# Will this change to a Trainium2 kernel pass its check?

The kernel runs 3 model parts in a row (fnetb, mingru, cerebras) on the 8 cores of one Trainium2 chip. It is written with Tile and Bass and kept as a source tree under src/, which a build step joins into one file. The check builds it, runs it in the instruction-level simulator with the race detector on, and compares the outputs with a reference. The source before the change passes.

## The change

~~~diff
--- a/src/cerebras/mix.py
+++ b/src/cerebras/mix.py
@@ -26,6 +26,7 @@
     waits(c.POOL, [c.links.sent.now, c.links.lent.now])
     wait(c.POOL, *c.links.ends.now)
     wait(c.POOL, c.dve, mixed)
+    c.links.probe()
     c.links.gather(c.links.mix, mem["all_mix"][:], mem["mix_t"][:], settle=False)
     c.holds(c.pool, mem["mix_t"], mem["all_mix"])
 
--- a/src/cerebras/out.py
+++ b/src/cerebras/out.py
@@ -7,7 +7,9 @@
     wait(c.PE, c.pool, c.sliced)
     c.PE.matmul(out, lhsT=mem["ident"][:], rhs=mem["x_slice"][:], start=True, stop=False)
     c.PE.matmul(out, lhsT=mem["ones"][:], rhs=mem["o_bias"][:], start=False, stop=False)
-    warm(c, 40)
+    for r in range(8):
+        wait(c.ACT, c.links.probes[r], 1)
+        wait(c.PE, c.links.probes[7 - r], 1)
     wait(c.PE, *c.links.mix.now)
     for head in range(12):
         g, i = divmod(head, 3)
--- a/src/common/exchange.py
+++ b/src/common/exchange.py
@@ -23,6 +23,8 @@
         self.shares = tick("shares_in")
         self.rows, self.stats, self.slices = (tick(n) for n in ("rows_in", "stats_in", "slices_in"))
         self.calm = tick("calm")
+        self.probes = [tick(f"probe{r}") for r in range(8)]
+        self.probed = tick("probed")
         self.hello = tick("hello")
         self.root = [tick(f"root{i}") for i in range(3)]
         self.reads = dict.fromkeys(range(8), 0)
@@ -83,6 +85,19 @@
         G, arrived = self.core.POOL, self.root[i]
         send = lambda arm, rank: self.transfer(arm, 0, arrived, theirs(rank), mine)
         return self.arms(send, lambda rank: G.wait_ge(arrived.sem, 96) if rank == 0 else None)
+    def probe(self):
+        c, G = self.core, self.core.POOL
+        for arm in G.switch_core_id(n=ARMS):
+            me = arm.logical % 8
+            for r in range(8):
+                to = route(arm, r)
+                m = to["dma_engine_mask"]
+                to["dma_engine_mask"] = m & -m
+                G.remote_sem_update(self.probes[me].sem, self.probed.sem, **to)
+        self.probed.arrives(8)
+        for t in self.probes:
+            t.arrives(1)
+        c.pool.by(G.nop())
     def greet(self, after):
         c, t = self.core, self.core.mem["hello"]
         v = c.dve.by(c.DVE.memset(t[:, 0:8], 0.0))
~~~

## Review

The change adds a semaphore probe to every rank before the mix gather and replaces warm-up matmuls by waits on probe semaphores. This look opens src/common/exchange.py to see how tick, route, transfer, gather and arms are defined and how they set semaphores. Which wait and increment rules do they follow?

~~~text
$ cat -n src/common/exchange.py | sed -n '1,80p'
1	from concourse.libnrt import PhysicalAddress
2	from concourse.replica_groups import get_dma_mask_from_physical, logical_to_physical_core_id
3	from src.common.tick import Tick, wait
4	ARMS = 128
5	def route(arm, rank):
6	    there = PhysicalAddress.from_phys(logical_to_physical_core_id(arm.logical - arm.logical % 8 + rank))
7	    return dict(pid=there.pnc, routing_id=there.rid, dma_engine_mask=get_dma_mask_from_physical(arm.pa.phys, there.phys))
8	def engines(to):
9	    return bin(to["dma_engine_mask"]).count("1")
10	def share_out(arm, rank):
11	    to, narrow = route(arm, rank), min(route(arm, r)["dma_engine_mask"] for r in range(8))
12	    if to["dma_engine_mask"] != narrow:
13	        to["dma_engine_mask"] &= ~narrow
14	    assert engines(to) == 8, to
15	    return to
16	class Links:
17	    def __init__(self, core):
18	        tick = lambda name: Tick(core.tc, name, fresh=True)
19	        self.core = core
20	        self.sent, self.lent, self.cast, self.read = (tick(n) for n in ("sent", "lent", "cast", "read"))
21	        self.pair, self.shared = ([tick(f"{n}{e}") for e in range(4)] for n in ("pair", "shared"))
22	        self.ends, self.mix, self.x = (tick(n) for n in ("ends_in", "mix_in", "x_in"))
23	        self.shares = tick("shares_in")
24	        self.rows, self.stats, self.slices = (tick(n) for n in ("rows_in", "stats_in", "slices_in"))
25	        self.calm = tick("calm")
26	        self.hello = tick("hello")
27	        self.root = [tick(f"root{i}") for i in range(3)]
28	        self.reads = dict.fromkeys(range(8), 0)
29	        self.waited = dict.fromkeys(range(8), 0)
30	    def to_pair(self, arrived, read, theirs, mine):
31	        c = self.core
32	        for arm in c.POOL.switch_core_id(n=ARMS):
33	            c.POOL.remote_dma(theirs, mine, arrived.sem, read.sem, **route(arm, arm.logical % 8 ^ 1))
34	        arrived.arrives(16)
35	        read.arrives(16)
36	        return c.pool.by(c.POOL.nop())
37	    def gather(self, arrived, theirs, mine, settle=True, pattern="R p f -> S p R f"):
38	        c, G = self.core, self.core.POOL
39	        G.remote_dma_broadcast_einops(theirs, mine, arrived.sem, self.cast.sem, repeat=pattern)
40	        self.cast.arrives(G.remote_dma_broadcast_local_sem_inc)
41	        arrived.arrives(16)
42	        if settle:
43	            wait(G, *self.cast.now)
44	        c.pool.by(G.nop())
45	    def deal(self, arrived, theirs, mine):
46	        c, G = self.core, self.core.POOL
47	        G.remote_dma_broadcast_einops(theirs, mine, arrived.sem, self.cast.sem, rearrange="R p (S f) -> S p R f")
48	        self.cast.arrives(G.remote_dma_broadcast_local_sem_inc)
49	        arrived.arrives(16)
50	        wait(G, *self.cast.now)
51	        c.pool.by(G.nop())
52	    def arms(self, send, landed=None):
53	        c, after = self.core, dict(self.reads)
54	        for arm in c.POOL.switch_core_id(n=ARMS):
55	            rank = arm.logical % 8
56	            after[rank] = self.reads[rank] + send(arm, rank)
57	            if landed:
58	                if after[rank] > self.waited[rank]:
59	                    c.POOL.wait_ge(self.read.sem, after[rank])
60	                landed(rank)
61	        self.reads = after
62	        if landed:
63	            self.waited = dict(after)
64	        return c.pool.by(c.POOL.nop())
65	    def transfer(self, arm, rank, arrived, theirs, mine, by=route):
66	        to = by(arm, rank)
67	        self.core.POOL.remote_dma(theirs, mine, arrived.sem, self.read.sem, **to)
68	        return engines(to)
69	    def fan_out(self, arrived, theirs, mine, await_=()):
70	        G, transfer = self.core.POOL, self.transfer
71	        def send(arm, rank):
72	            return sum(transfer(arm, r, arrived, theirs, mine(r), share_out) for r in range(8)) if rank == 0 else 0
73	        def landed(rank):
74	            for tick in await_:
75	                G.wait_ge(tick.sem, 8)
76	        return self.arms(send, landed if await_ else None)
77	    def swap(self, arrived, theirs, mine):
78	        send = lambda arm, rank: sum(self.transfer(arm, r, arrived, theirs(rank % 2), mine(r)) for r in (rank, rank ^ 1))
79	        return self.arms(send, lambda rank: self.core.POOL.wait_ge(arrived.sem, 32))
80	    def calm_down(self):
~~~

The diff places c.links.probe() in src/cerebras/mix.py just before the mix gather, after waits on the pool engine. This look opens that file. Which waits stand ahead of the probe on the pool engine?

~~~text
$ cat -n src/cerebras/mix.py | sed -n '1,60p'
1	from src.common.tick import wait, waits
2	def new(core, spread, valued):
3	    c, mem = core, core.mem
4	    wait(c.PE, c.dve, spread)
5	    wait(c.PE, c.act, valued)
6	    for i in range(3):
7	        to = c.bank[1][:, 0:192].rearrange("p (b h) -> p h b", h=3)[:, i]
8	        c.PE.matmul(to, lhsT=mem["new_v"][:, 128 * i : 128 * i + 128], rhs=mem["spread"][:, i, :], start=i == 0, stop=False, skip_group_check=True)
9	def cached(core, ready):
10	    c, mem, out = core, core.mem, core.bank[1]
11	    order = [(i, half) for half in (0, 1) for i in (0, 1, 2)] + [(i, half) for i in range(3, 16) for half in (0, 1)]
12	    for i, half in order:
13	        wait(c.PE, c.dve, ready[half])
14	        waits(c.PE, c.stream.placed[f"value{i}"])
15	        for q in range(3 * i, 3 * i + 3):
16	            for s in (2 * half, 2 * half + 1):
17	                lhsT, rhs = mem["values"][:, q, 128 * s : 128 * s + 128], mem["weights_t"][:, s, 4 * q : 4 * q + 4]
18	                ins = c.PE.matmul(out[:, 4 * q : 4 * q + 4], lhsT=lhsT, rhs=rhs, start=False, stop=q == 47 and s == 3, skip_group_check=True)
19	    wait(c.DVE, c.pe, c.pe.by(ins))
20	    v = c.dve.by(c.DVE.tensor_copy(mem["mix_t"][:], out[:, 0:192]))
21	    c.holds(c.pe, *c.names("new_v", "spread", "values", "weights_t"), out)
22	    c.holds(c.dve, mem["mix_t"], out)
23	    return v
24	def exchange(core, mixed):
25	    c, mem = core, core.mem
26	    waits(c.POOL, [c.links.sent.now, c.links.lent.now])
27	    wait(c.POOL, *c.links.ends.now)
28	    wait(c.POOL, c.dve, mixed)
29	    c.links.gather(c.links.mix, mem["all_mix"][:], mem["mix_t"][:], settle=False)
30	    c.holds(c.pool, mem["mix_t"], mem["all_mix"])
~~~

The diff replaces warm(c, 40) in src/cerebras/out.py with sixteen waits on the ACT and PE engines. This look opens that file. Which instructions follow the waits?

~~~text
$ cat -n src/cerebras/out.py | sed -n '1,60p'
1	from src.common.arena import BF
2	from src.common.ready import warm
3	from src.common.tick import wait
4	def project(core):
5	    c, mem, out = core, core.mem, core.bank[0][:, 0:192]
6	    w = c.stream.use("co")
7	    wait(c.PE, c.pool, c.sliced)
8	    c.PE.matmul(out, lhsT=mem["ident"][:], rhs=mem["x_slice"][:], start=True, stop=False)
9	    c.PE.matmul(out, lhsT=mem["ones"][:], rhs=mem["o_bias"][:], start=False, stop=False)
10	    warm(c, 40)
11	    wait(c.PE, *c.links.mix.now)
12	    for head in range(12):
13	        g, i = divmod(head, 3)
14	        lhsT = mem["all_mix"][:, 2 * g : 2 * g + 2, :].rearrange("p r (b h) -> p h (r b)", h=3)[:, i]
15	        ins = c.PE.matmul(out, lhsT=lhsT, rhs=w[:, head, :], start=False, stop=head == 11)
16	    v = c.pe.by(ins)
17	    c.stream.free("co")
18	    c.holds(c.pe, *c.names("ident", "x_slice", "ones", "o_bias", "all_mix"), c.bank[0])
19	    return v
20	def exchange(core, summed):
21	    c, mem, x = core, core.mem, core.mem["x_sent"]
22	    out = c.bank[0][:, 0:192]
23	    wait(c.DVE, c.pe, summed)
24	    c.DVE.tensor_copy(x[:, 0:96].bitcast(BF), out)
25	    v = c.dve.by(c.DVE.bn_stats(x[:, 96:102], out))
26	    c.dve.by(c.DVE.tensor_copy(mem["x_own"][:], out))
27	    wait(c.POOL, c.dve, v)
28	    c.links.gather(c.links.x, mem["all_x"][:], x[:])
29	    c.holds(c.dve, x, mem["x_own"], c.bank[0])
30	    c.holds(c.pool, x, mem["all_x"])
~~~

Links makes each Tick with fresh=True. Open hazards: semaphore supply and leftover probed increments; ACT and PE blocked ahead of work. Where are Links, exchange and project called?

~~~text
$ grep -rnE 'Links\(|exchange\(|project\(|warm\(|alloc_semaphore|\.base|fresh|for_loop|greet|calm|links\.cast|cast\.now' src
src/schedule.py:48:    warm(c, 36)
src/schedule.py:49:    c.links.greet(c.table[5].now)
src/schedule.py:76:    warm(c, idle)
src/schedule.py:83:    warm(c, 12)
src/schedule.py:94:    warm(c, 26)
src/schedule.py:107:    carry.exchange(c, joined)
src/schedule.py:136:    wait(c.POOL, *c.links.cast.now)
src/schedule.py:159:    warm(c, 24)
src/schedule.py:161:    warm(c, 6)
src/schedule.py:174:    mix.exchange(c, mixed)
src/schedule.py:176:    output.exchange(c, output.project(c))
src/schedule.py:179:    c.links.calm_down()
src/schedule.py:181:    warm(c, 90)
src/schedule.py:184:    warm(c, 12)
src/schedule.py:185:    dense.exchange(c, dense.shares(c, ready))
src/schedule.py:186:    warm(c, 30)
src/common/arena.py:7:        self.nc, self.base = nc, -(-nc.sbuf_base // 32) * 32
src/common/arena.py:18:        t = self.nc.alloc_sbuf_tensor_at(name, list(shape), dtype, offset=self.base + start + offset)
src/common/core.py:18:        self.links = Links(self)
src/common/core.py:30:        assert tick.n > tick.base, tick.name
src/common/core.py:40:            t.base, t.seen = t.n, {}
src/common/core.py:48:            self.done.setdefault((tick.sem, n - tick.base), []).append(t[:])
src/common/core.py:50:            if t.n > t.base:
src/common/core.py:51:                self.done.setdefault((t.sem, t.n - t.base), [])
src/common/project.py:3:def project(core, out, w, x, slot):
src/common/tick.py:2:    def __init__(self, tc, name, fresh=False):
src/common/tick.py:3:        self.sem = tc.alloc_semaphore(name, fresh=fresh)
src/common/tick.py:4:        self.name, self.n, self.base, self.seen = name, 0, 0, {}
src/common/tick.py:16:    if value > max(tick.base, tick.seen.get(id(eng), 0)):
src/common/tick.py:17:        eng.wait_ge(tick.sem, value - tick.base)
src/common/exchange.py:18:        tick = lambda name: Tick(core.tc, name, fresh=True)
src/common/exchange.py:25:        self.calm = tick("calm")
src/common/exchange.py:43:            wait(G, *self.cast.now)
src/common/exchange.py:50:        wait(G, *self.cast.now)
src/common/exchange.py:80:    def calm_down(self):
src/common/exchange.py:81:        self.arms(lambda arm, rank: 0, lambda rank: self.core.POOL.nop().then_inc(self.calm.sem, 1) if rank else None)
src/common/exchange.py:86:    def greet(self, after):
src/common/exchange.py:95:                c.POOL.nop().then_inc(self.calm.sem, 1)
src/common/exchange.py:97:        c.marks["calm"] = (self.calm, self.calm.arrives(1))
src/common/ready.py:2:def warm(core, n):
(52 lines in all)
~~~

The grep pointed to src/schedule.py lines 174 and 176 for exchange and project, and to lines 136 to 186 for the cast wait, the mix exchange and what follows. This look reads that part. What stands between the mix exchange, the projection and the calm_down call?

~~~text
$ cat -n src/schedule.py | sed -n '110,189p'
110	    prepared = trail.prepare(c, sided)
111	    c.keys.flip("aaaaaaaa")
112	    received = carry.receive(c)
113	    c.keys.flip("aaaaa")
114	    counts = trail.trail(c, carry.combine(c, received), prepared)
115	    c.stream.pump()
116	    product = lambda s: out.product(c, s, "go", 6, lambda f: (c.dve, counts[s, f]), "out_bias")
117	    sums.send(c, 2, product(1))
118	    preload(c, F.Sqrt)
119	    product(0)
120	def gated_part(c):
121	    mem = c.mem
122	    c.keys.flip("adada")
123	    summed = sums.receive(c, 2)
124	    c.stream.pump()
125	    wait(c.ACT, *c.rows_sent)
126	    ready = turn_over(c, 2, summed, mingru.EPS, False, mem["xt0"], mingru.MLP_GAIN, keep=mem["keep"], idle=16, function=F.Silu)
127	    counts = gated.up(c, mem["xt0"], ready)
128	    c.stream.pump()
129	    product = lambda s: out.product(c, s, "md", 8, lambda f: (c.dve, counts[f // 2, s]))
130	    sums.send(c, 3, product(1))
131	    product(0)
132	    c.keys.flip("adadada")
133	def hand_over(c):
134	    summed = sums.receive(c, 3)
135	    a, d = sums.copy(c, 0, c.mem["keep"], [n for _, n in summed])
136	    wait(c.POOL, *c.links.cast.now)
137	    wait(c.POOL, c.act, a)
138	    wait(c.POOL, c.dve, d)
139	    keep = c.mem["keep"]
140	    c.stream.pump()
141	    of = lambda t, r: t[64 * (r % 2) : 64 * (r % 2) + 64]
142	    c.links.fan_out(c.links.rows, c.mem["row_in"][:], lambda r: of(keep[:], r))
143	    counted = norm.stats(c, [keep[:, 0:384], keep[:, 384:768]], cerebras.EPS, True, [(c.act, a), (c.dve, d)])
144	    wait(c.POOL, *counted[0])
145	    stat = c.mem["stat"][:, 0:4]
146	    v = c.links.fan_out(c.links.stats, c.mem["stat_in"][:, 0:4], lambda r: of(stat, r), (c.links.rows, c.links.stats))
147	    x_slice, row_in = c.mem["x_slice"], c.mem["row_in"]
148	    c.sliced = c.links.swap(c.links.slices, lambda h: x_slice[64 * h : 64 * h + 64, :], lambda r: row_in[:, 192 * (r % 4) : 192 * (r % 4) + 192])
149	    c.holds(c.pool, *c.names("keep", "row_in", "x_slice", "stat", "stat_in"))
150	    c.holds(c.dve, keep)
151	    return v
152	def attention(c, arrived):
153	    mem = c.mem
154	    c.stream.pump()
155	    c.keys.flip("aaaaaaaddad")
156	    assert c.keys.n == BANKS
157	    c.stream.pump()
158	    normalized = intake.normalize(c, arrived)
159	    warm(c, 24)
160	    ready = intake.flip(c, normalized)
161	    warm(c, 6)
162	    q, k = heads.query_and_key(c, ready)
163	    preload(c, F.Exp)
164	    multiplied = scores.multiply(c, q, k)
165	    scored = scores.cached(c, c.keys, q)
166	    new = scores.new(c, multiplied)
167	    c.stream.pump()
168	    d, a, spread = weights.rows(c, scored, new)
169	    v = heads.value(c)
170	    ready = weights.columns(c, d, a)
171	    mix.new(c, spread, v)
172	    mixed = mix.cached(c, ready)
173	    preload(c, F.Sqrt)
174	    mix.exchange(c, mixed)
175	def dense_part(c):
176	    output.exchange(c, output.project(c))
177	    c.holds(c.pool, *c.parts[0])
178	    send_rows(c, 1)
179	    c.links.calm_down()
180	    c.stream.pump()
181	    warm(c, 90)
182	    ready = widen.flip(c, widen.normalize(c))
183	    preload(c, F.Gelu_apprx_tanh)
184	    warm(c, 12)
185	    dense.exchange(c, dense.shares(c, ready))
186	    warm(c, 30)
187	    last.finish(c, dense.total(c), c.third)
~~~

The grep over src/ pointed to src/common/core.py lines 18 to 51 for Links, base, seen and done. This look reads that file. How are semaphore counts handed over between blocks, and does a tick outside the lists there get reset or declared?

~~~text
$ cat -n src/common/core.py | sed -n '1,80p'
1	from src.common.arena import Arena
2	from src.common.columns import Columns
3	from src.common.exchange import Links
4	from src.common.stream import Stream
5	from src.common.tick import Tick
6	class Core:
7	    def __init__(self, tc, ins, outs):
8	        self.tc, self.nc, self.ins, self.outs = tc, tc.nc, ins, outs
9	        nc = tc.nc
10	        self.PE, self.ACT, self.DVE, self.POOL, self.SP = nc.tensor, nc.scalar, nc.vector, nc.gpsimd, nc.sync
11	        self.pe, self.act, self.dve, self.pool = (Tick(tc, n) for n in ("pe", "act", "dve", "pool"))
12	        self.first, self.early, self.small, self.last = (Tick(tc, n) for n in ("first", "early", "small", "last"))
13	        self.table = [Tick(tc, f"table{i}") for i in range(7)]
14	        self.mem = Arena(nc)
15	        self.bank = self.mem.banks
16	        self.columns = Columns(self)
17	        self.stream = Stream(self)
18	        self.links = Links(self)
19	        self.listed = [self.pe, self.act, self.dve, self.pool, self.first, self.early, self.small, self.last]
20	        self.listed += self.table + self.stream.ticks
21	        self.together = [self.first, self.early, self.small, self.last, *self.table]
22	        self.free = {}
23	        self.marks = {}
24	        self.evacuated = [[] for _ in range(8)]
25	        self.kept = 0
26	        self.held = {}
27	    def section(self, name):
28	        return Section(self, name)
29	    def holds(self, tick, *tensors):
30	        assert tick.n > tick.base, tick.name
31	        self.held.update({(id(t), tick.name): (tick, tick.n, t) for t in tensors})
32	    def names(self, *names):
33	        return [self.mem[n] for n in names]
34	class Section:
35	    def __init__(self, core, name):
36	        self.core, self.name = core, name
37	    def __enter__(self):
38	        c = self.core
39	        for t in c.listed:
40	            t.base, t.seen = t.n, {}
41	        self.done, c.held = {}, {}
42	        self.ctx = c.tc.tile_critical(name=self.name, done=self.done)
43	        return self.ctx.__enter__()
44	    def __exit__(self, *error):
45	        c = self.core
46	        for tick, n, t in c.held.values():
47	            n = tick.n if tick in c.together else n
48	            self.done.setdefault((tick.sem, n - tick.base), []).append(t[:])
49	        for t in c.listed:
50	            if t.n > t.base:
51	                self.done.setdefault((t.sem, t.n - t.base), [])
52	        return self.ctx.__exit__(*error)
~~~

The core.py lines show only the listed ticks get a new base; links ticks stay at base 0, so the new waits for 1 compile as plain waits. The src/common/exchange.py lines show remote_dma but no remote_sem_update, and the grep showed alloc_semaphore at src/common/tick.py line 3, so their meaning must come from the libraries. This look searches the stubs. Where are they declared?

~~~text
$ grep -rnE 'def remote_sem_update|def remote_dma|def _checking_signals|def alloc_semaphore|def switch_core_id' lib/concourse
(library or docs, not printed)
~~~

The stub grep pointed to lib/concourse/tile_rust.pyi line 734 for alloc_semaphore in Tile. This look reads its surroundings. What does fresh mean?

~~~text
$ cat -n lib/concourse/tile_rust.pyi | sed -n '715,775p'
(library or docs, not printed)
~~~

The stub at line 734 of lib/concourse/tile_rust.pyi showed that a semaphore from alloc_semaphore, fresh or not, is reset and given back at the close of the context, unless free_semaphores does so sooner inside a critical section. No wait on probed appears in the diff. What do docs say about the closing clear and unwaited increments?

~~~text
$ grep -rnE 'clear(ed|s|ing)?\b.*(semaphore|sem\b|increment|wait)|(semaphore|sem\b|increment).*clear(ed|s|ing)?\b|SemaphoreRace|local_sem|semaphore race' docs
(library or docs, not printed)
~~~

The docs search showed 02-tile.md lines 160, 161 and 173 on sections with done= and line 319, by which neither a Sync dependency nor tc.strict_bb_all_engine_barrier() covers the finish of a send that has a local_sem. This look searches src for ends of sends. Where are sent, lent, cast, read and calm waited?

~~~text
$ grep -rnE 'links\.(sent|lent|cast|read|pair|shared|shares|rows|stats|slices|root|hello|x\b|mix\b|ends|calm)|\.read\.sem|marks|TileContext|section\(|tile_critical|barrier' src
src/schedule.py:22:    with c.section("all layers"):
src/schedule.py:136:    wait(c.POOL, *c.links.cast.now)
src/schedule.py:142:    c.links.fan_out(c.links.rows, c.mem["row_in"][:], lambda r: of(keep[:], r))
src/schedule.py:146:    v = c.links.fan_out(c.links.stats, c.mem["stat_in"][:, 0:4], lambda r: of(stat, r), (c.links.rows, c.links.stats))
src/schedule.py:148:    c.sliced = c.links.swap(c.links.slices, lambda h: x_slice[64 * h : 64 * h + 64, :], lambda r: row_in[:, 192 * (r % 4) : 192 * (r % 4) + 192])
src/schedule.py:179:    c.links.calm_down()
src/common/sums.py:24:        wait(eng, *c.links.sent.now)
src/common/sums.py:28:    c.links.to_pair(c.links.pair[e], c.links.sent, into[:], out[:])
src/common/sums.py:32:    wait(c.PE, *c.links.pair[e].now)
src/common/sums.py:42:    c.links.to_pair(c.links.shared[e], c.links.lent, xt[:, 1], xt[:, 0])
src/common/sums.py:44:    return [ready, [c.links.shared[e].now]]
src/common/flip.py:21:        wait(eng, *c.links.lent.now)
src/common/core.py:23:        self.marks = {}
src/common/core.py:27:    def section(self, name):
src/common/core.py:42:        self.ctx = c.tc.tile_critical(name=self.name, done=self.done)
src/common/stream.py:53:            if row[0] in c.marks:
src/common/stream.py:54:                wait(c.SP, *c.marks[row[0]])
src/common/stream.py:55:            return row[0] in c.marks
src/common/exchange.py:59:                    c.POOL.wait_ge(self.read.sem, after[rank])
src/common/exchange.py:67:        self.core.POOL.remote_dma(theirs, mine, arrived.sem, self.read.sem, **to)
src/common/exchange.py:97:        c.marks["calm"] = (self.calm, self.calm.arrives(1))
src/mingru/carry.py:26:    c.links.gather(c.links.ends, mem["steps_t"][:, 1, :], mem["step_t"][:], False, "R p f -> S (R p) f")
src/mingru/carry.py:33:    c.ACT.wait_ge(c.links.ends.sem, c.late.count)
src/cerebras/mix.py:26:    waits(c.POOL, [c.links.sent.now, c.links.lent.now])
src/cerebras/mix.py:27:    wait(c.POOL, *c.links.ends.now)
src/cerebras/mix.py:29:    c.links.gather(c.links.mix, mem["all_mix"][:], mem["mix_t"][:], settle=False)
src/cerebras/widen.py:9:        wait(eng, *c.links.x.now)
src/cerebras/dense.py:50:    c.links.deal(c.links.shares, c.mem["came"][:], out[:])
src/cerebras/dense.py:57:    wait(c.PE, *c.links.shares.now)
src/cerebras/out.py:11:    wait(c.PE, *c.links.mix.now)
src/cerebras/out.py:28:    c.links.gather(c.links.x, mem["all_x"][:], x[:])
~~~

The docs search pointed to docs/trainium-docs/programming-models/02-tile.md lines 160 to 173 on sections with done=. This look reads that page part. Which semaphores must be waited for or listed?

~~~text
$ cat -n docs/trainium-docs/programming-models/02-tile.md | sed -n '136,180p'
(library or docs, not printed)
~~~

Sends count on cast, sent, lent and read, which have waits, while probed has none; 02-tile.md line 169 says, for a section with done=, that the body itself has to await a DMA with an unlisted semaphore, because the drains do not. The src grep pointed to src/schedule.py line 22 for the section all layers, which holds the change. This look reads the start of that file. What stands after the last instruction, and is anything waited for before the context closes?

~~~text
$ cat -n src/schedule.py | sed -n '1,32p'
1	from concourse import mybir
2	from src import plan
3	from src.cerebras import config as cerebras, dense, finish as last, heads, intake, mix, out as output, prepare, scores, weights, widen
4	from src.cerebras.keys import BANKS, Keys
5	from src.common import consts, norm, sums
6	from src.common.arena import BF
7	from src.common.core import Core
8	from src.common.flip import flip
9	from src.common.held import Late, Places, slots
10	from src.common.ready import preload, spare, warm
11	from src.common.tick import wait
12	from src.fnetb import angles, columns, config as fnetb, down, finish, tables, tokens, up
13	from src.mingru import carry, config as mingru, gates, out, scan, sides, trail, up as gated
14	F = mybir.ActivationFunctionType
15	def run(tc, ins, outs):
16	    c = Core(tc, ins, outs)
17	    plan.place(c)
18	    plan.stream(c)
19	    c.turned, c.keys, c.pairs, c.scanned = [], Keys(c), 0, [0, 0]
20	    c.parts = [[c.nc.dram_tensor(f"gather{i}{n}", [256, 768], BF) for n in range(4)] for i in (0, 1)]
21	    c.third = c.nc.dram_tensor("gather2", [128, 1536], BF)
22	    with c.section("all layers"):
23	        fnet_layer(c)
24	        gates_part(c)
25	        gated_part(c)
26	        attention(c, hand_over(c))
27	        dense_part(c)
28	    wide = lambda ap: ap.rearrange("(a b) d -> a (b d)", b=4)
29	    stores = [(wide(outs[i][256 * n : 256 * n + 256, :]), wide(part[:, :])) for i, parts in enumerate(c.parts) for n, part in enumerate(parts)]
30	    for some in (stores, [(outs[2][:, :], c.third[:, :])]):
31	        store(c, some)
32	def store(c, pairs):
~~~

The last lines show one section, all layers, then stores, and no wait on probed; the links ticks of src/common/exchange.py are not listed in core.py lines 19 to 20. Still open: whether the pool of semaphores holds nine more. Does the run report the unwaited local increments?

## Verdict

1. The change adds nine fresh semaphores, sends eight data-less signals per core before the mix gather, and replaces warm(c, 40) by waits on ACT and PE.
2. Blocking: src/cerebras/mix.py line 26 on puts the probe behind waits on POOL; src/schedule.py lines 174 and 176 trace the exchange before the projection. In trace order each new wait follows its signal, so no cycle of waits is seen.
3. Data: line 11 of src/cerebras/out.py still waits for mix before all_mix is read, so that order stays.
4. Local ends: transfers count on read, waited at exchange.py line 59; gathers count on cast, waited at lines 43 and 50; to_pair uses sent and lent, waited at mix.py line 26. The eight increments of probed per core have no wait in the diff.
5. The stub at tile_rust.pyi line 734 says that a semaphore from alloc_semaphore is reset at the close of the context, unless free_semaphores does so sooner inside a critical section, and 02-tile.md line 169 says that in a section with done= the drains do not wait for a DMA whose semaphore is unlisted. The clear of probed is therefore likely unordered with its increments. This risk weighs most and likely comes out as a semaphore race. The supply of semaphores stays open.

Forecast: semaphore race.

## The check

~~~text
tile_stack_fnetb_mingru_cerebras.py: 51 modules, 1768 lines
E   concourse.bass_interp.WorkerRaceCondition: Worker process crashed during simulation: 2 (exit code 1), 3 (exit code 1), 4 (exit code 1), 5 (exit code 1), 6 (exit code 1), 7 (exit code 1), 8 (exit code 1)
E   Worker 2 raised bass_rust.SemaphoreRace: Pool (I-11938) clears semaphore 150:probed from 8 to 0 but is not ordered after these increments of it, which may then land after it:
E     Pool (I-7337) (incremented it to 1)
E     Pool (I-7338) (incremented it to 2)
E     Pool (I-7339) (incremented it to 3)
E     Pool (I-7340) (incremented it to 4)
E     Pool (I-7341) (incremented it to 5)
E     Pool (I-7342) (incremented it to 6)
E     Pool (I-7343) (incremented it to 7)
E     Pool (I-7344) (incremented it to 8)
E   (The other workers' errors are in this exception's `raised`, and on stderr.)
1 failed
~~~

## Finding the cause

The run answers the question with a SemaphoreRace: Pool clears semaphore 150:probed from 8 to 0 unordered after eight Pool increments. This look searches check.log. Do other workers name other semaphores, such as probe0 to probe7, or the same probed semaphore?

~~~text
$ grep -rnE 'SemaphoreRace|RaceCondition|clears semaphore|warn' check.log
29:bass_rust.SemaphoreRace: Pool (I-11938) clears semaphore 150:probed from 8 to 0 but is not ordered after these increments of it, which may then land after it:
51:bass_rust.SemaphoreRace: Pool (I-11938) clears semaphore 150:probed from 8 to 0 but is not ordered after these increments of it, which may then land after it:
73:bass_rust.SemaphoreRace: Pool (I-11938) clears semaphore 150:probed from 8 to 0 but is not ordered after these increments of it, which may then land after it:
95:bass_rust.SemaphoreRace: Pool (I-11938) clears semaphore 150:probed from 8 to 0 but is not ordered after these increments of it, which may then land after it:
117:bass_rust.SemaphoreRace: Pool (I-11938) clears semaphore 150:probed from 8 to 0 but is not ordered after these increments of it, which may then land after it:
139:bass_rust.SemaphoreRace: Pool (I-11938) clears semaphore 150:probed from 8 to 0 but is not ordered after these increments of it, which may then land after it:
161:bass_rust.SemaphoreRace: Pool (I-11938) clears semaphore 150:probed from 8 to 0 but is not ordered after these increments of it, which may then land after it:
183:E   concourse.bass_interp.WorkerRaceCondition: Worker process crashed during simulation: 2 (exit code 1), 3 (exit code 1), 4 (exit code 1), 5 (exit code 1), 6 (exit code 1), 7 (exit code 1), 8 (exit code 1)
184:E   Worker 2 raised bass_rust.SemaphoreRace: Pool (I-11938) clears semaphore 150:probed from 8 to 0 but is not ordered after these increments of it, which may then land after it:
~~~

The message named probed and its eight increments, issued by the probe before the mix gather. This look reads the probe in the changed src/common/exchange.py as it stands. Are the lines the same as in the diff, and on which lines do they lie?

~~~text
$ cat -n src/common/exchange.py | sed -n '80,115p'
80	        send = lambda arm, rank: sum(self.transfer(arm, r, arrived, theirs(rank % 2), mine(r)) for r in (rank, rank ^ 1))
81	        return self.arms(send, lambda rank: self.core.POOL.wait_ge(arrived.sem, 32))
82	    def calm_down(self):
83	        self.arms(lambda arm, rank: 0, lambda rank: self.core.POOL.nop().then_inc(self.calm.sem, 1) if rank else None)
84	    def to_root(self, i, theirs, mine):
85	        G, arrived = self.core.POOL, self.root[i]
86	        send = lambda arm, rank: self.transfer(arm, 0, arrived, theirs(rank), mine)
87	        return self.arms(send, lambda rank: G.wait_ge(arrived.sem, 96) if rank == 0 else None)
88	    def probe(self):
89	        c, G = self.core, self.core.POOL
90	        for arm in G.switch_core_id(n=ARMS):
91	            me = arm.logical % 8
92	            for r in range(8):
93	                to = route(arm, r)
94	                m = to["dma_engine_mask"]
95	                to["dma_engine_mask"] = m & -m
96	                G.remote_sem_update(self.probes[me].sem, self.probed.sem, **to)
97	        self.probed.arrives(8)
98	        for t in self.probes:
99	            t.arrives(1)
100	        c.pool.by(G.nop())
101	    def greet(self, after):
102	        c, t = self.core, self.core.mem["hello"]
103	        v = c.dve.by(c.DVE.memset(t[:, 0:8], 0.0))
104	        wait(c.POOL, c.dve, v)
105	        wait(c.POOL, *after)
106	        send = lambda arm, rank: self.transfer(arm, rank ^ 1, self.hello, t[:, 8:16], t[:, 0:8])
107	        def landed(rank):
108	            c.POOL.wait_ge(self.hello.sem, 16)
109	            if rank == 0:
110	                c.POOL.nop().then_inc(self.calm.sem, 1)
111	        self.arms(send, landed)
112	        c.marks["calm"] = (self.calm, self.calm.arrives(1))
113	        c.holds(c.dve, t)
114	        c.holds(c.pool, t)
~~~

Pool issues the clear in the message, so a wait on probed is to be placed ahead of that clear. This look searches the changed src. Where does probed occur, and which Pool waits follow the mix gather?

~~~text
$ grep -rnE 'probe|wait\((c\.POOL|G)|waits\(c\.POOL' src
src/schedule.py:136:    wait(c.POOL, *c.links.cast.now)
src/schedule.py:137:    wait(c.POOL, c.act, a)
src/schedule.py:138:    wait(c.POOL, c.dve, d)
src/schedule.py:144:    wait(c.POOL, *counted[0])
src/common/sums.py:26:    wait(c.POOL, c.act, a)
src/common/sums.py:27:    wait(c.POOL, c.dve, d)
src/common/sums.py:41:        wait(c.POOL, tick, n)
src/common/exchange.py:26:        self.probes = [tick(f"probe{r}") for r in range(8)]
src/common/exchange.py:27:        self.probed = tick("probed")
src/common/exchange.py:45:            wait(G, *self.cast.now)
src/common/exchange.py:52:        wait(G, *self.cast.now)
src/common/exchange.py:88:    def probe(self):
src/common/exchange.py:96:                G.remote_sem_update(self.probes[me].sem, self.probed.sem, **to)
src/common/exchange.py:97:        self.probed.arrives(8)
src/common/exchange.py:98:        for t in self.probes:
src/common/exchange.py:104:        wait(c.POOL, c.dve, v)
src/common/exchange.py:105:        wait(c.POOL, *after)
src/mingru/carry.py:25:    wait(c.POOL, c.dve, v)
src/cerebras/mix.py:26:    waits(c.POOL, [c.links.sent.now, c.links.lent.now])
src/cerebras/mix.py:27:    wait(c.POOL, *c.links.ends.now)
src/cerebras/mix.py:28:    wait(c.POOL, c.dve, mixed)
src/cerebras/mix.py:29:    c.links.probe()
src/cerebras/dense.py:48:    wait(c.POOL, *c.act.now)
src/cerebras/dense.py:49:    wait(c.POOL, *c.dve.now)
src/cerebras/finish.py:8:    wait(c.POOL, c.dve, v)
src/cerebras/out.py:11:        wait(c.ACT, c.links.probes[r], 1)
src/cerebras/out.py:12:        wait(c.PE, c.links.probes[7 - r], 1)
src/cerebras/out.py:29:    wait(c.POOL, c.dve, v)
~~~

The grep shows that probed occurs in src/ on lines 27, 96 and 97 of src/common/exchange.py, with no wait, and check.log names the same semaphore in each of its seven reports. The patch puts a wait on Pool in src/cerebras/out.py behind the wait for the projection. Does the run then pass, or does it report another semaphore?

The message names the Pool instruction I-11938, which clears semaphore 150:probed from 8 to 0 without being ordered after eight increments that belong to I-7337 to I-7344. Line 96 of src/common/exchange.py issues eight signals per core with probed as local semaphore, one for each r of the loop in line 92. The message says that these increments may land after the clear. Line 97 counts 8, but a grep over src/ shows no wait on probed. The waits in lines 11 and 12 of src/cerebras/out.py are on the probes, which line 96 passes as the remote semaphores of the signals. The closing clear therefore has no order with the eight increments. The call of probe in line 29 of src/cerebras/mix.py set this off.

~~~diff
--- a/src/cerebras/out.py
+++ b/src/cerebras/out.py
@@ -27,6 +27,7 @@
     v = c.dve.by(c.DVE.bn_stats(x[:, 96:102], out))
     c.dve.by(c.DVE.tensor_copy(mem["x_own"][:], out))
     wait(c.POOL, c.dve, v)
+    wait(c.POOL, *c.links.probed.now)
     c.links.gather(c.links.x, mem["all_x"][:], x[:])
     c.holds(c.dve, x, mem["x_own"], c.bank[0])
     c.holds(c.pool, x, mem["all_x"])
~~~

The kernel likely passes: Pool waits for probed to reach 8 before the gather of x, so its later clear is ordered after the eight increments. The wait stands behind the projection, which itself waits for the probes, so likely it costs little time and blocks nothing.

~~~text
tile_stack_fnetb_mingru_cerebras.py: 51 modules, 1769 lines
Relative error of output 0 in the simulator: 3.646e-03
Relative error of output 1 in the simulator: 6.452e-03
Relative error of output 2 in the simulator: 7.542e-03
1 passed
~~~

## Why

In src/common/exchange.py, probe sends eight remote_sem_update signals per core and passes probed as the local semaphore of each. The change waits on the eight remote semaphores in src/cerebras/out.py, on ACT and PE, but no line under src/ waits on probed. The first run raised SemaphoreRace: Pool clears probed from 8 to 0 without being ordered after its eight increments, I-7337 to I-7344. The one-line patch, a Pool wait for probed.now in exchange of src/cerebras/out.py, passed with the signals and the ACT and PE waits kept, so the two runs isolate the missing wait. Here a local semaphore failed at its clear when nothing waited for its increments and held when Pool waited for the full count, as Pool also waits on cast, sent and lent in the source before the change.

Read before the verdict: src/common/exchange.py:1-80, src/cerebras/mix.py:1-60, src/cerebras/out.py:1-60, src/schedule.py:110-189, src/common/core.py:1-80, lib/concourse/tile_rust.pyi:715-775, docs/trainium-docs/programming-models/02-tile.md:136-180, src/schedule.py:1-32.
